# Will this change to a Trainium2 kernel pass its check?

The kernel runs 3 model parts in a row (dcn, ernie, nllbd) on the 8 cores of one Trainium2 chip. It is written with Tile and Bass and kept as a source tree under src/, which a build step joins into one file. The check builds it, runs it in the instruction-level simulator with the race detector on, and compares the outputs with a reference. The source before the change passes.

## The change

~~~diff
--- a/src/common/kit.py
+++ b/src/common/kit.py
@@ -17,7 +17,7 @@
         self.model.bank_of = self.arena.bank_of
         self.flags: set[str] = set()
         self.chain = None
-        self.left: dict[str, float] = {}
+        self.ranks: dict[str, int] = {}
         self.stream, self.pipeline = Stream(self, loads), Pipeline(self)
         self.sb, self.ring = self.arena.sb, self.arena.ring
         self.exchanges: dict[str, float] = {}
@@ -35,7 +35,7 @@
         self.log.append((stage, self.model.now))
         self.stream.pump()
     def stage(self, name: str, groups):
-        self.chain.left = self.left.get(name, self.chain.left)
+        self.chain.rank = self.ranks.get(name, self.chain.rank)
         self.enter(name)
         yield from groups
         self.flags.add(name)
--- a/src/common/weave.py
+++ b/src/common/weave.py
@@ -9,9 +9,8 @@
         except StopIteration as end:
             return end.value
 class Chain:
-    def __init__(self, name: str, groups):
-        self.name, self.groups, self.done, self.group = name, groups, False, None
-        self.left = 0.0
+    def __init__(self, name: str, groups, rank: int):
+        self.name, self.groups, self.rank, self.done, self.group = name, groups, rank, False, None
     def trace(self) -> None:
         self.group = next(self.groups, None)
         self.done = self.group is None
@@ -28,13 +27,13 @@
     for chain in chains:
         trace(chain)
     while any(not c.done for c in chains):
-        waiting = sorted(((c.start(model, kit.flags), -c.left, i) for i, c in enumerate(chains) if not c.done))
-        start, left, i = waiting[0]
+        waiting = sorted(((c.start(model, kit.flags), -c.rank, i) for i, c in enumerate(chains) if not c.done))
+        start, rank, i = waiting[0]
         chain = chains[i]
         assert start < float("inf"), [(c.name, c.group) for c in chains]
         engine, *rest = chain.group
         if engine != AFTER:
-            rivals = [w for w in waiting if w[1] < left and chains[w[2]].group[0] != AFTER]
+            rivals = [w for w in waiting if w[1] < rank and chains[w[2]].group[0] != AFTER]
             for other_start, _, j in sorted(rivals, key=lambda w: w[1]):
                 patience = min(PATIENCE, rest[0]) if chains[j].group[0] == engine else SAME
                 if other_start < start + patience:
--- a/src/schedule.py
+++ b/src/schedule.py
@@ -21,13 +21,10 @@
     "ernie.hT.all.a": 8.5, "ernie.osum.in.a": 6.0, "ernie.h2T.all.a": 6.0, "ernie.part.in.a": 5.0,
     "nllbd.in": 5.0, "nllbd.mix.own": 4.5, "nllbd.mix.cross": 4.5, "nllbd.part.in": 4.0,
 }
-LEFT = {
-    "ernie.norm": 200, "nllbd.mem": 90, "ernie.qkv.a": 100, "ernie.attn.a": 99, "ernie.o.a": 98, "ernie.x1.a": 78, "ernie.up.a": 70,
-    "ernie.out.a": 60, "nllbd.in": 56, "nllbd.qkv": 48, "nllbd.attn": 46, "nllbd.o": 38, "nllbd.cq": 33, "nllbd.cattn": 30,
-    "nllbd.co": 22, "nllbd.up": 18, "nllbd.down": 14, "nllbd.out": 7,
-    "ernie.attn.e": 95, "ernie.attn.b": 94, "ernie.attn.c": 85, "ernie.x1.b": 75, "ernie.x1.c": 60, "ernie.out.b": 20, "ernie.out.c": 14,
-    "nllbd.ckv": 40, "ernie.qkv.e": 96, "ernie.qkv.b": 97, "ernie.qkv.c": 90, "ernie.o.b": 84, "ernie.o.c": 72, "ernie.up.b": 54,
-    "ernie.down.b": 44, "ernie.up.c": 38, "ernie.down.c": 30,
+RANKS = {
+    **{f"ernie.{name}": 8 for name in ("attn.e", "attn.b", "attn.c", "x1.b", "x1.c", "out.b", "out.c")},
+    **{f"ernie.{name}": 6 for name in ("qkv.e", "qkv.b", "qkv.c", "o.b", "o.c")},
+    **{name: 3 for name in ("nllbd.ckv", "ernie.up.b", "ernie.down.b", "ernie.up.c", "ernie.down.c")},
 }
 def run(tc, ins, outs) -> None:
     with tc.sbuf_pool(name="sbuf", bufs=1) as sbuf, tc.psum_pool(name="psum", bufs=1) as psum, tc.manual_schedule():
@@ -38,13 +35,11 @@
         with exchange.opened(kit, landings) as kit.net:
             dcn(kit)
             kit.exchanges, kit.outputs = EXCHANGES, make_outputs(kit)
-            kit.left = LEFT
-            weave(kit, [Chain("long", long_chain(kit)), Chain("heavy", heavy_chain(kit)), Chain("light", light_chain(kit))])
+            kit.ranks = RANKS
+            weave(kit, [Chain("long", long_chain(kit), 5), Chain("heavy", heavy_chain(kit), 8), Chain("light", light_chain(kit), 6)])
             kit.enter("end.fill")
-            kit.outputs["out1.c"].send()
-            kit.outputs["out1.c"].own()
+            kit.outputs["out1.c"].finish(fence=True)
             nllbd_leave.finish(kit)
-            kit.outputs["out1.c"].finish(fence=True)
         kit.enter("end")
         print("LOG", kit.model.free[PE], [(n, round(t, 1)) for n, t in kit.log])
 def make_outputs(kit) -> dict:
@@ -155,6 +150,9 @@
     for name in ("out1.e", "out1.b"):
         kit.outputs[name].finish()
     yield from stage("ernie.out.c", ernie_leave.run(kit, low, C))
+    yield POOL, 0.1
+    kit.outputs["out1.c"].send()
+    kit.outputs["out1.c"].own()
 def light_chain(kit):
     ring, stage, landed = kit.ring(3, 3), kit.stage, kit.net.landed
     yield AFTER, "nllbd.mem"
~~~

## Review

The diff replaces LEFT's priorities with ranks in src/schedule.py and moves the send and own of out1.c into the heavy chain. This look reads src/schedule.py from line 108 onward to ask which chains release and claim tiles, and which stage flags they wait on.

~~~text
$ cat -n src/schedule.py | sed -n '108,187p'
108	    yield from stage("ernie.x1.a", oproj.norm(kit, high, A))
109	    yield PE, 0.2
110	    kit.vec.turn("nllbd.norms", high)
111	    yield from stage("ernie.up.a", mlp.up(kit, high, A))
112	    yield from stage("ernie.down.a", mlp.down(kit, high, A))
113	    y0.own()
114	    yield from stage("ernie.out.a", ernie_leave.run(kit, high, A))
115	    yield from stage("nllbd.in", nllbd_enter.send(kit))
116	    yield from nllbd_enter.begin(kit)
117	    yield from narrow.norm(kit, high, kit.sb("nllbd.in"), "a", parts=2)
118	    yield from stage("nllbd.qkv", narrow.qkv(kit, high))
119	    yield from stage("nllbd.attn", attend.own(kit, high))
120	    banks = yield from residual.begin(kit, high, "o")
121	    yield from stage("nllbd.o", residual.run(kit, banks, "o", kit.sb("nllbd.in")))
122	    yield from stage("nllbd.cq", narrow.norm(kit, high, kit.sb("nllbd.x"), "c"))
123	    yield from narrow.cross_q(kit, high)
124	    yield AFTER, "nllbd.ckv"
125	    yield from stage("nllbd.cattn", attend.cross(kit, high))
126	    banks = yield from residual.begin(kit, high, "co")
127	    yield from stage("nllbd.co", residual.run(kit, banks, "co", kit.sb("nllbd.x")))
128	    yield from stage("nllbd.up", narrow.norm(kit, high, kit.sb("nllbd.x"), "m"))
129	    yield from nllbd_mlp.up(kit, high)
130	    yield from stage("nllbd.down", nllbd_mlp.down(kit, high))
131	    y0.finish()
132	    y1a.own()
133	    y1a.finish()
134	    ps = yield from nllbd_leave.begin(kit, high)
135	    yield from stage("nllbd.out", nllbd_leave.run(kit, ps))
136	def heavy_chain(kit):
137	    low, stage, landed = kit.ring(0, 3), kit.stage, kit.net.landed
138	    rings = kit.ring(0, 2), kit.ring(2, 1), kit.ring(2, 1)
139	    yield AFTER, "ernie.qkv.e"
140	    yield from stage("ernie.attn.e", attention.attend(kit, "e", (1,), *rings))
141	    yield AFTER, "ernie.qkv.b"
142	    yield from stage("ernie.attn.b", attention.attend(kit, "b", (2, 3), *rings))
143	    yield AFTER, "ernie.qkv.c"
144	    yield from stage("ernie.attn.c", attention.attend(kit, "c", (4, 5), *rings))
145	    for c in (B, C):
146	        yield from landed(f"ernie.osum.in.{c.name}")
147	        yield from stage(f"ernie.x1.{c.name}", oproj.norm(kit, low, c))
148	    yield from landed("ernie.part.in.b")
149	    yield from stage("ernie.out.b", ernie_leave.run(kit, low, B))
150	    for name in ("out1.e", "out1.b"):
151	        yield POOL, 0.1
152	        kit.outputs[name].send()
153	        kit.outputs[name].own()
154	    yield from landed("ernie.part.in.c")
155	    for name in ("out1.e", "out1.b"):
156	        kit.outputs[name].finish()
157	    yield from stage("ernie.out.c", ernie_leave.run(kit, low, C))
158	def light_chain(kit):
159	    ring, stage, landed = kit.ring(3, 3), kit.stage, kit.net.landed
160	    yield AFTER, "nllbd.mem"
161	    yield from stage("ernie.qkv.e", qkv.run(kit, ring, QUERIES["e"]))
162	    for name in "bc":
163	        yield from landed(f"ernie.hT.all.{name}")
164	        yield from stage(f"ernie.qkv.{name}", qkv.run(kit, ring, QUERIES[name]))
165	        if name == "b":
166	            yield from stage("nllbd.ckv", memory.products(kit, ring))
167	    for c in (B, C):
168	        yield AFTER, f"ernie.attn.{c.name}"
169	        yield from stage(f"ernie.o.{c.name}", oproj.run(kit, ring, c))
170	    for c in (B, C):
171	        yield from landed(f"ernie.h2T.all.{c.name}")
172	        yield from stage(f"ernie.up.{c.name}", mlp.up(kit, ring, c))
173	        yield from stage(f"ernie.down.{c.name}", mlp.down(kit, ring, c))
~~~

The lines show heavy_chain waiting on qkv.e, qkv.b and qkv.c flags, light_chain setting them, and part.in.b awaited before out1.e is sent. The next look follows kit.stage and kit.ring from the diff to src/common/kit.py, to ask how stages are ordered.

~~~text
$ cat -n src/common/kit.py | sed -n '1,75p'
1	from src.common.arena import Arena
2	from src.common.model import Model, Timed
3	from src.common.pipeline import Pipeline
4	from src.common.stream import Stream
5	SBUF_LIMIT = 207 * 1024
6	def whole(tensor):
7	    return tensor[tuple(slice(None) for _ in tensor.shape)]
8	class Kit:
9	    def __init__(self, tc, ins, outs, sbuf, psum, stages, slots, loads):
10	        self.model = Model()
11	        self.tc, self.nc = tc, Timed(tc.nc, self.model)
12	        self.ins = {name: whole(t) for name, t in ins.items()}
13	        self.outs = [whole(t) for t in outs]
14	        self.stages = {s.name for s in stages}
15	        self.entered: set[str] = set()
16	        self.arena = Arena(sbuf, psum, slots, stages, SBUF_LIMIT)
17	        self.model.bank_of = self.arena.bank_of
18	        self.flags: set[str] = set()
19	        self.chain = None
20	        self.left: dict[str, float] = {}
21	        self.stream, self.pipeline = Stream(self, loads), Pipeline(self)
22	        self.sb, self.ring = self.arena.sb, self.arena.ring
23	        self.exchanges: dict[str, float] = {}
24	        self.hooks: dict[str, list] = {}
25	        self.log: list[tuple[str, float]] = []
26	        self.rank = self.tc.nc.sync.partition_id()
27	        self.parity = self.rank % 2
28	        self.rank_dve = self.tc.nc.vector.partition_id()
29	        self.parity_dve = self.rank_dve % 2
30	        self.net = None
31	        self.vec = None
32	    def enter(self, stage: str) -> None:
33	        assert stage in self.stages, stage
34	        self.entered.add(stage)
35	        self.log.append((stage, self.model.now))
36	        self.stream.pump()
37	    def stage(self, name: str, groups):
38	        self.chain.left = self.left.get(name, self.chain.left)
39	        self.enter(name)
40	        yield from groups
41	        self.flags.add(name)
42	    def born(self, slot: str) -> bool:
43	        return self.arena.slots[slot].born in self.entered
44	    def event(self, name: str, inst=None) -> None:
45	        self.stream.event(name, inst)
~~~

The first look left open which memory the interleaved stages use, and which chains release it. This grep follows attend, qkv.run and kit.sb from the schedule lines to ask where SBUF tiles are placed, claimed, or given back across src/.

~~~text
$ grep -rnE 'bank_of|def (ring|sb|place|attend|run|claim|give|free|turn|take|put|finish|send|own)\b|flags|kit\.ring\(' src
src/ernie/rope.py:32:    def finish():
src/ernie/leave.py:5:def run(kit, ring, c):
src/ernie/enter.py:7:def run(kit, ring):
src/ernie/attention.py:16:def attend(kit, name: str, blocks, for_scores, for_turns, for_mix):
src/ernie/qkv.py:6:def run(kit, ring, q):
src/ernie/oproj.py:6:def run(kit, ring, c):
src/nllbd/leave.py:12:def run(kit, ps):
src/nllbd/leave.py:23:def finish(kit) -> None:
src/nllbd/enter.py:4:def send(kit):
src/nllbd/attend.py:35:def own(kit, ring):
src/nllbd/residual.py:18:def run(kit, banks: list, name: str, x):
src/schedule.py:32:def run(tc, ins, outs) -> None:
src/schedule.py:66:    turns = kit.ring(2, 4)
src/schedule.py:69:    tiles = cross.start(kit, kit.ring(0, 2))
src/schedule.py:72:    kit.vec.turn("dcn.cols", kit.ring(6, 1))
src/schedule.py:75:    deep.first(kit, kit.ring(2, 4))
src/schedule.py:77:    sums = deep.start_second(kit, kit.ring(2, 2))
src/schedule.py:79:    cross.run(kit, 1, pairs.banks(kit.ring(0, 2), 4))
src/schedule.py:82:    sums = deep.last(kit, kit.ring(4, 4))
src/schedule.py:84:    tail.cross(kit, kit.ring(0, 4))
src/schedule.py:88:    kit.vec.turn("ernie.cols", kit.ring(3, 1))
src/schedule.py:92:    high, stage, landed = kit.ring(6, 2), kit.stage, kit.net.landed
src/schedule.py:100:    yield from stage("ernie.norm", ernie_enter.run(kit, kit.ring(0, 4)))
src/schedule.py:101:    yield from rope.tables(kit, kit.ring(2, 2))
src/schedule.py:103:    kit.vec.turn("nllbd.turned", kit.ring(7, 1))
src/schedule.py:104:    yield from stage("nllbd.mem", memory.turned(kit, kit.ring(0, 2)))
src/schedule.py:137:    low, stage, landed = kit.ring(0, 3), kit.stage, kit.net.landed
src/schedule.py:138:    rings = kit.ring(0, 2), kit.ring(2, 1), kit.ring(2, 1)
src/schedule.py:159:    ring, stage, landed = kit.ring(3, 3), kit.stage, kit.net.landed
src/dcn/cross.py:14:def run(kit, layer: int, tiles: list) -> None:
src/dcn/tail.py:35:def finish(kit, sums) -> None:
src/common/model.py:23:        self.bank_of: dict[str, int] = {}
src/common/model.py:38:        if name in self.bank_of:
src/common/model.py:39:            base = self.bank_of[name] * BANK
src/common/model.py:51:    def put(self, table: dict, place, time: float, engine: str) -> None:
src/common/model.py:57:    def run(self, engine: str, took: float, outs: list, ins: list, columns_: tuple = ()) -> None:
src/common/mm.py:18:def turn(kit, ps, src, rows: int) -> None:
src/common/kit.py:17:        self.model.bank_of = self.arena.bank_of
src/common/kit.py:18:        self.flags: set[str] = set()
src/common/kit.py:41:        self.flags.add(name)
(56 lines in all)
~~~

The lines show rings (0,3), (3,3) and (6,2) for heavy, light and long; placement itself was not shown. This grep asks where slots, chain attributes, left and fence are set or read in src/.

~~~text
$ grep -rnE '\.left\b|\.chain\b|LEFT|\.born|\.dies|born=|class Slot|class Stage|fence|SLOTS|STAGES|Slot\(|Stage\(' src
src/ernie/plan.py:14:        Slot(at("raw"), (P, n), BF16, at("qkv"), at("qkv"), copies=3),
src/ernie/plan.py:15:        Slot(at("rope"), (P, n), BF16, at("qkv"), at("qkv"), copies=4),
src/ernie/plan.py:16:        *([Slot(at("vT"), (P, n), BF16, at("qkv"), at("qkv"))] if q.keys else []),
src/ernie/plan.py:21:        Slot(at("p"), (P, 1, keys * P), BF16, at("attn"), at("attn"), copies=3),
src/ernie/plan.py:22:        Slot(at("pT"), (P, keys, HEADS, P), BF16, at("attn"), at("attn"), copies=2),
src/ernie/plan.py:23:        Slot(at("sm"), (P, 3, 1), F32, at("attn"), at("attn"), copies=4),
src/ernie/plan.py:29:        Slot(at("mix"), (P, HEADS, CORES, c.share), BF16, first_mix, at("o")),
src/ernie/plan.py:30:        Slot(at("osum"), (P, CORES, KD, c.share), BF16, at("o"), at("x1")),
src/ernie/plan.py:31:        Slot(at("x1T"), (P, KD, c.share), F32, at("x1"), at("out")),
src/ernie/plan.py:32:        Slot(at("x1g"), (P, KD, c.share), F32, at("x1"), at("x1")),
src/ernie/plan.py:33:        Slot(at("sq"), (P, KD, c.share), BF16, at("x1"), at("x1")),
src/ernie/plan.py:34:        Slot(at("ms"), (c.share, 1), F32, at("x1"), at("x1")),
src/ernie/plan.py:35:        Slot(at("diag"), (c.share, c.share), F32, at("x1"), at("x1")),
src/ernie/plan.py:36:        Slot(at("h2T"), (P, KD, c.share), BF16, at("x1"), at("up")),
src/ernie/plan.py:37:        Slot(at("th"), (P, c.tokens), F32, at("up"), at("up"), copies=2),
src/ernie/plan.py:38:        Slot(at("act"), (P, c.tokens), F32, at("up"), at("up"), copies=2),
src/ernie/plan.py:39:        Slot(at("hidT"), (P, KH, c.tokens), BF16, at("up"), at("down")),
src/ernie/plan.py:40:        Slot(at("part"), (P, CORES, KD, c.share), BF16, at("down"), at("out")),
src/ernie/plan.py:41:        Slot(at("yT"), (P, KD, c.share), BF16, at("out"), at("out")),
src/ernie/plan.py:42:        Slot(at("y"), (c.share, D), BF16, at("out"), "end" if c is A else "end.fill"),
src/ernie/plan.py:45:    out = [Slot(f"ernie.hT.all.{name}", (P, CORES, KD, SHARE), BF16, born, f"ernie.qkv.{last}") for name, last in zip("abc", "ebc")]
src/ernie/plan.py:49:            Slot(at("osum.in"), (P, CORES, KD, c.share), BF16, born, at("x1")),
src/ernie/plan.py:50:            Slot(at("h2T.all"), (P, CORES, KD, c.share), BF16, born, at("up")),
src/ernie/plan.py:51:            Slot(at("part.in"), (P, CORES, KD, c.share), BF16, born, at("out")),
src/ernie/plan.py:59:        *(Slot(f"ernie.hT.{name}", (P, KD, SHARE), BF16, "ernie.norm", "ernie.attn.a") for name in "abc"[:PARTS]),
src/ernie/plan.py:60:        Slot("ernie.wq", (P, KD, HEADS * P), BF16, "dcn.in", qkv),
src/ernie/plan.py:61:        Slot("ernie.wk", (P, KD, P), BF16, "dcn.in", qkv),
src/ernie/plan.py:62:        Slot("ernie.wv", (P, KD, P), BF16, "dcn.in", qkv),
src/ernie/plan.py:63:        Slot("ernie.wo", (P, HEADS, D), BF16, "dcn.c2", f"ernie.o.{C.name}"),
src/ernie/plan.py:64:        Slot("ernie.wg", (P, KD, HIDDEN), BF16, "ernie.norm", f"ernie.up.{C.name}"),
src/ernie/plan.py:65:        Slot("ernie.wu", (P, KD, HIDDEN), BF16, "ernie.norm", f"ernie.up.{C.name}"),
src/ernie/plan.py:66:        Slot("ernie.wd", (P, KH, D), BF16, "dcn.c2", f"ernie.down.{C.name}"),
src/ernie/plan.py:67:        Slot("ernie.cs", (P, 2, BLOCKS, 64), BF16, "dcn.in", "ernie.norm"),
src/ernie/plan.py:68:        Slot("ernie.cs2", (P, 2, BLOCKS, 64, 2), BF16, "dcn.c2", "ernie.norm"),
src/ernie/plan.py:69:        Slot("ernie.cosT", (P, TOKENS), BF16, "ernie.norm", qkv),
src/ernie/plan.py:70:        Slot("ernie.sinT", (P, TOKENS), BF16, "ernie.norm", qkv),
src/ernie/plan.py:71:        Slot("ernie.y0T", (P, KD, MINE), BF16, "ernie.norm", f"ernie.x1.{C.name}"),
src/ernie/plan.py:72:        Slot("ernie.y0g", (P, KD, MINE), F32, "ernie.norm", "ernie.norm"),
src/ernie/plan.py:73:        Slot("ernie.junk", (P, HALF), BF16, "dcn.c2", "dcn.c2", copies=2),
src/ernie/plan.py:74:        Slot("ernie.ss", (P, 2), F32, "dcn.c2", "ernie.norm"),
(131 lines in all)
~~~

The lines answer that slots carry a birth and a death stage, but the output is cut short, so readers of left and fence beyond it were not shown. The next look opens the class named in src/common/kit.py:1 to ask whether slots are placed by a fixed stage list and what a mismatch with traced order does.

~~~text
$ cat -n src/common/arena.py | sed -n '1,80p'
1	from dataclasses import dataclass
2	from src.common.dims import BANK, BANKS, P, size_of
3	ALIGN = 32
4	MARGINS = ((16.0, 20.0), (12.0, 15.0), (8.0, 15.0), (5.0, 12.0), (1.0, 10.0))
5	@dataclass(frozen=True)
6	class Stage:
7	    name: str
8	    start: float
9	    end: float
10	    chain: int = 0
11	@dataclass(frozen=True)
12	class Slot:
13	    name: str
14	    shape: tuple
15	    dtype: object
16	    born: str
17	    dies: str
18	    copies: int = 1
19	    @property
20	    def stride(self) -> int:
21	        n = size_of(self.dtype)
22	        for d in self.shape[1:]:
23	            n *= d
24	        return -(-n // ALIGN) * ALIGN
25	    @property
26	    def nbytes(self) -> int:
27	        return self.stride * self.copies
28	def place(slots: list[Slot], stages: list[Stage], margins=MARGINS[-1]) -> tuple[dict[str, int], int]:
29	    near, far = margins
30	    at = {s.name: (i, s) for i, s in enumerate(stages)}
31	    life = {}
32	    for s in slots:
33	        (a, born), (b, dies) = at[s.born], at[s.dies]
34	        assert s.name not in life and born.start <= dies.end, s.name
35	        life[s.name] = (a, born, b, dies)
36	    def before(x, y) -> bool:
37	        (_, _, end, dies), (start, born, _, _) = x, y
38	        if dies.chain == born.chain:
39	            return end < start and dies.end + near <= born.start
40	        return dies.end + far <= born.start
41	    def apart(x, y) -> bool:
42	        return before(x, y) or before(y, x)
43	    done: list[tuple[int, int, tuple]] = []
44	    offsets = {}
45	    for slot in sorted(slots, key=lambda s: (-s.nbytes, life[s.name][0], life[s.name][2])):
46	        mine = life[slot.name]
47	        busy = sorted((lo, hi) for lo, hi, other in done if not apart(mine, other))
48	        start = 0
49	        for lo, hi in busy:
50	            if start + slot.nbytes <= lo:
51	                break
52	            start = max(start, hi)
53	        offsets[slot.name] = start
54	        done.append((start, start + slot.nbytes, mine))
55	    return offsets, max(hi for _, hi, _ in done)
56	class Ring:
57	    def __init__(self, arena: "Arena", first: int, count: int, more: tuple = ()):
58	        assert first + count <= BANKS
59	        self.arena, self.banks, self.count, self.turn = arena, [*range(first, first + count), *more], count + len(more), 0
60	    def next(self, shape, dtype, name: str = "ps"):
61	        nbytes = size_of(dtype)
62	        for d in shape[1:]:
63	            nbytes *= d
64	        wide = -(-nbytes // BANK)
65	        if self.turn % self.count + wide > self.count:
66	            self.turn = 0
67	        bank = self.banks[self.turn % self.count]
68	        self.turn = (self.turn + wide) % self.count
69	        return self.arena.bank(bank, shape, dtype, name)
70	class Arena:
71	    def __init__(self, sbuf, psum, slots: list[Slot], stages: list[Stage], limit: int):
72	        self.sbuf, self.psum = sbuf, psum
73	        self.slots = {s.name: s for s in slots}
74	        for margins in MARGINS:
75	            self.offsets, self.total = place(slots, stages, margins)
76	            if self.total <= limit:
77	                break
78	        assert self.total <= limit, f"the plan takes {self.total} bytes of a partition, {limit} are there"
79	        self.tiles: dict[tuple[str, int], object] = {}
80	        self.bank_of: dict[str, int] = {}
~~~

Lines 28 to 55 answer the question: offsets come from fixed Stage times, and slots of different chains may share bytes when those times are far enough apart, so a changed traced order is a hazard. This look reads the rest of the arena to ask what happens when a tile is opened over bytes of another.

~~~text
$ cat -n src/common/arena.py | sed -n '79,130p'
79	        self.tiles: dict[tuple[str, int], object] = {}
80	        self.bank_of: dict[str, int] = {}
81	    def sb(self, name: str, copy: int = 0):
82	        slot = self.slots[name]
83	        copy %= slot.copies
84	        if (name, copy) not in self.tiles:
85	            offset = self.offsets[name] + copy * slot.stride
86	            tile = self.sbuf.tile(list(slot.shape), slot.dtype, offset=offset, name=f"{name.replace('.', '_')}_{copy}")
87	            self.tiles[name, copy] = tile
88	        return self.tiles[name, copy]
89	    def bank(self, bank: int, shape, dtype, name: str):
90	        assert shape[0] <= P
91	        tile = self.psum.tile(list(shape), dtype, offset=bank * BANK, name=name)
92	        self.bank_of[tile[:].tensor.name] = bank
93	        return tile
94	    def ring(self, first: int, count: int, more: tuple = ()) -> Ring:
95	        return Ring(self, first, count, more)
~~~

Lines 81 to 88 answer that a tile is opened once at its fixed offset with no test of who else lies there. This grep asks for the fixed times and chains of the stages of plan.py, and for the other uses of left and fence that the cut output hid.

~~~text
$ grep -rnE '"(ernie\.)?(attn|qkv|up|down|out|x1|o|norm)\.?[abce]?", *-?[0-9]|nllbd\.[a-z]+", *[0-9]|STAGES|Stage\(|kit\.left|chain\.left|fence|born =|def at\(' src
src/nllbd/leave.py:25:    kit.nc.gpsimd.memset(kit.sb("fence")[:], 0.0)
src/schedule.py:34:        kit = Kit(tc, ins, outs, sbuf, psum, plan.STAGES, plan.slots(), plan.loads())
src/schedule.py:41:            kit.left = LEFT
src/schedule.py:47:            kit.outputs["out1.c"].finish(fence=True)
src/common/kit.py:38:        self.chain.left = self.left.get(name, self.chain.left)
src/common/outputs.py:22:    def finish(self, fence: bool = False) -> None:
src/common/outputs.py:26:        if fence:
src/common/outputs.py:27:            kit.nc.gpsimd.memset(kit.sb("fence")[:], 0.0)
src/common/consts.py:18:        Slot("fence", (1, 8), F32, first, last),
src/common/vectors.py:16:    def at(self) -> dict[str, int]:
src/common/exchange.py:28:        return self.kit.nc.gpsimd.tensor_copy(out=self.kit.sb("fence")[:1, :1], in_=some[:1, :1])
src/plan.py:9:    ("dcn.d3", 35, 40), ("dcn.c2", 39, 52), ("ernie.norm", 51, 63), ("nllbd.mem", 60, 66), ("ernie.qkv.a", 63, 75),
src/plan.py:10:    ("ernie.attn.a", 72, 79), ("ernie.o.a", 76, 82), ("ernie.x1.a", 79, 94), ("ernie.up.a", 91, 117),
src/plan.py:11:    ("ernie.down.a", 114, 123), ("ernie.out.a", 120, 134), ("nllbd.in", 131, 146), ("nllbd.qkv", 143, 156),
src/plan.py:12:    ("nllbd.attn", 153, 160), ("nllbd.o", 157, 170), ("nllbd.cq", 167, 178), ("nllbd.cattn", 175, 183),
src/plan.py:13:    ("nllbd.co", 180, 195), ("nllbd.up", 192, 201), ("nllbd.down", 198, 203), ("nllbd.out", 200, 206),
src/plan.py:17:    ("ernie.attn.e", 74, 88), ("ernie.attn.b", 85, 104), ("ernie.attn.c", 101, 119), ("ernie.x1.b", 116, 132),
src/plan.py:18:    ("ernie.x1.c", 129, 165), ("ernie.out.b", 162, 189), ("ernie.out.c", 186, 208), ("end.fill", 205, 206),
src/plan.py:21:    ("nllbd.ckv", 83, 84), ("ernie.qkv.e", 63, 77), ("ernie.qkv.b", 74, 97), ("ernie.qkv.c", 94, 104),
src/plan.py:22:    ("ernie.o.b", 101, 119), ("ernie.o.c", 116, 132), ("ernie.up.b", 129, 155), ("ernie.down.b", 152, 165),
src/plan.py:23:    ("ernie.up.c", 162, 176), ("ernie.down.c", 173, 206),
src/plan.py:25:STAGES = [Stage(*s, chain) for chain, stages in enumerate((LONG, HEAVY, LIGHT)) for s in stages]
~~~

src/plan.py:9-25 gives the times and three chains; the grep shows left used in src/common/kit.py:38 and src/schedule.py:41, with weave.py matched by no pattern. Hazards named: tiles whose fixed windows overlap under ranks, attention reading qkv before it is written, PSUM banks, and out1.c order. This look follows qkv.run from light_chain to ask what it writes and into which tiles.

~~~text
$ cat -n src/ernie/qkv.py | sed -n '1,60p'
1	from src.common.dims import ACT, BF16, CORES, F32, KD, P, SHARE
2	from src.common.mm import busy, in_units, turn
3	from src.common.model import DVE, PE, SCALAR, Emptied
4	from src.ernie import rope
5	from src.ernie.config import HEADS, SCALE
6	def run(kit, ring, q):
7	    nc, wq, v, every = kit.nc, kit.sb("ernie.wq"), kit.sb("ernie.v"), kit.sb(f"ernie.hT.all.{'abc'[q.part]}")
8	    qT, kT, wide = kit.sb("ernie.qT"), kit.sb("ernie.kT"), SHARE * CORES
9	    all_cols = slice(q.part * wide, (q.part + 1) * wide)
10	    def of_keys(k: int):
11	        tokens = every[:, :, k, :]
12	        return tokens.rearrange("p r (e u) -> p e r u", e=2) if q.part == 0 else tokens
13	    def project(weight, rhs, n: int):
14	        ps = ring.next((P, n), F32)
15	        yield from in_units(nc, ps, ps[:], [(weight[:, k, :], rhs(k)) for k in range(KD)], n)
16	        return ps
17	    of_queries = lambda k: every[:, :, k, q.start : q.start + q.share]
18	    heads = [(wq[:, :, m * P : (m + 1) * P], of_queries, q.cols, qT[:, m, q.cols], SCALE) for m in range(HEADS)]
19	    keys = [(kit.sb("ernie.wk")[:], of_keys, all_cols, kT[:, all_cols], 1.0)]
20	    finish = None
21	    for i, (weight, rhs, cols, out, scale) in enumerate(keys * q.keys + heads):
22	        n = cols.stop - cols.start
23	        ps = yield from project(weight, rhs, n)
24	        raw = kit.sb(f"ernie.raw.{q.name}", i)[:, :n]
25	        yield SCALAR, 0.35, ps[:]
26	        nc.scalar.activation(out=raw, in_=ps[:], func=ACT.Copy, scale=scale)
27	        if finish:
28	            yield from finish
29	        yield DVE, 0.4, raw
30	        finish = rope.turn_pairs(kit, ring, raw, out, cols, q.name, 2 * i)
31	    if q.keys:
32	        vT = kit.sb(f"ernie.vT.{q.name}")
33	        ps = yield from project(kit.sb("ernie.wv")[:], of_keys, wide)
34	        yield SCALAR, 0.38, ps[:]
35	        nc.scalar.copy(out=vT[:], in_=ps[:])
36	    yield from finish
37	    if q.keys:
38	        back = ring.next((P, 2, P), BF16)
39	        yield PE, busy(2, P), Emptied(back), vT[:]
40	        for j in range(2):
41	            turn(kit, back[:, j, :], vT[:, j * P : (j + 1) * P], P)
42	        yield DVE, 0.3, back[:]
43	        nc.vector.tensor_copy(out=v[:, 2 * q.part : 2 * q.part + 2, :], in_=back[:])
~~~

The lines answer that qkv.run writes qT, kT and v; in light_chain (schedule.py:160-161) qkv.e waits for the flag of nllbd.mem alone, with no landing of hT.all.a. Ranks put light's qkv.e at 6 above long's 5, so qkv.e and attn.e could run before qkv.a. This look asks what long does between nllbd.mem and qkv.a.

~~~text
$ cat -n src/schedule.py | sed -n '86,108p'
86	    rope.double(kit)
87	    warm(kit, 22)
88	    kit.vec.turn("ernie.cols", kit.ring(3, 1))
89	    kit.model.reset()
90	    tail.finish(kit, sums)
91	def long_chain(kit):
92	    high, stage, landed = kit.ring(6, 2), kit.stage, kit.net.landed
93	    y0, y1a = kit.outputs["out0"], kit.outputs["out1.a"]
94	    kit.hooks = {
95	        "ernie.osum.in.a": [lambda: ernie_enter.gather(kit, 2)],
96	        "ernie.h2T.all.a": [lambda: y0.send(1)],
97	        "nllbd.in": [lambda: y0.send(1)],
98	        "nllbd.mix.own": [lambda: y0.send(2), lambda: y1a.send(1)],
99	    }
100	    yield from stage("ernie.norm", ernie_enter.run(kit, kit.ring(0, 4)))
101	    yield from rope.tables(kit, kit.ring(2, 2))
102	    yield PE, 0.2
103	    kit.vec.turn("nllbd.turned", kit.ring(7, 1))
104	    yield from stage("nllbd.mem", memory.turned(kit, kit.ring(0, 2)))
105	    yield from stage("ernie.qkv.a", qkv.run(kit, high, QUERIES["a"]))
106	    yield from stage("ernie.attn.a", attention.attend(kit, "a", (0,), high, high, high))
107	    yield from stage("ernie.o.a", oproj.run(kit, high, A))
108	    yield from stage("ernie.x1.a", oproj.norm(kit, high, A))
~~~

Long shows qkv.a follows nllbd.mem at lines 104-105, and no flag shown orders it before light's qkv.e or heavy's attn.e; no landing is shown there either. The look follows attend from heavy_chain:140 to ask which key columns and v blocks attn.e reads, and whether any flag for qkv.a is awaited there.

~~~text
$ cat -n src/ernie/attention.py | sed -n '1,62p'
1	from src.common.dims import BF16, F32, HALF, P, spans
2	from src.common.mm import busy, turn
3	from src.common.model import DVE, PE, SCALAR, Emptied
4	from src.common.softmax import divide, peak, powers
5	from src.ernie.config import HEADS, home, keys_of
6	ONE = slice(0, 1)
7	def scores(kit, ps, head: int, block: int) -> None:
8	    nc, width, masks, kT = kit.nc, keys_of(block) * P, kit.sb("masks"), kit.sb("ernie.kT")
9	    q = kit.sb("ernie.qT")[:, head, block * P : (block + 1) * P]
10	    mask = (masks[:, 0::2, :], masks[:, 1:3, :])[block] if block < 2 else masks[:, 0, :]
11	    masked = slice(width - (2 * P if block < 2 else P), width)
12	    nc.tensor.matmul(ps[:, masked], lhsT=kit.sb("ident")[:], rhs=mask, start=True, stop=False)
13	    nc.tensor.matmul(ps[:, masked], lhsT=q, rhs=kT[:, masked], start=False, stop=True)
14	    for a, n in spans(masked.start, HALF):
15	        nc.tensor.matmul(ps[:, a : a + n], lhsT=q, rhs=kT[:, a : a + n], start=True, stop=True)
16	def attend(kit, name: str, blocks, for_scores, for_turns, for_mix):
17	    nc, v = kit.nc, kit.sb("ernie.v")
18	    tile = lambda part, i: kit.sb(f"ernie.{part}.{name}", i)
19	    def begin(i: int, block: int, head: int):
20	        width = keys_of(block) * P
21	        ps = for_scores.next((P, 1, width), F32)
22	        yield PE, busy(1, width + P), Emptied(ps), kit.sb("ernie.qT")[:, head, block * P : (block + 1) * P], kit.sb("ernie.kT")[:, :width]
23	        scores(kit, ps[:, 0, :], head, block)
24	        probs, stats = tile("p", i)[:, :, :width], tile("sm", i)
25	        yield DVE, 0.07 + width / 960, ps[:]
26	        peak(kit, ps, stats, ONE)
27	        yield SCALAR, 0.3 + width / 1200, stats[:, 0, :]
28	        powers(kit, ps, probs, stats, 0)
29	        return i, block, head, probs
30	    def turned(i: int, block: int, head: int, probs):
31	        yield DVE, 0.5, tile("sm", i)[:, 1, :]
32	        divide(kit, probs, tile("sm", i), ONE)
33	        n = keys_of(block)
34	        back = for_turns.next((P, n, P), BF16)
35	        yield PE, busy(n, P), Emptied(back), probs
36	        for k in range(n):
37	            turn(kit, back[:, k, :], probs[:, 0, k * P : (k + 1) * P], P)
38	        on_dve = head == 1 and block < 2
39	        yield (DVE if on_dve else SCALAR), 0.1 + n * P / 1200, back[:]
40	        copy = nc.vector.tensor_copy if on_dve else nc.scalar.copy
41	        copy(out=tile("pT", block)[:, :n, head, :], in_=back[:])
42	    def mixed(block: int):
43	        pT, n = tile("pT", block), keys_of(block)
44	        chunk, cores, cols = home(block)
45	        ps = for_mix.next((P, HEADS, P), F32)
46	        yield PE, busy(n, 2 * P), Emptied(ps), pT[:, :n, :, :], v[:, :n, :]
47	        for k in range(n):
48	            nc.tensor.matmul(ps[:], lhsT=v[:, k, :], rhs=pT[:, k, :, :], start=k == 0, stop=k == n - 1)
49	        yield DVE, 0.42, ps[:]
50	        out = kit.sb(f"ernie.mix.{chunk.name}")[:, :, cores, cols]
51	        nc.vector.tensor_copy(out=out, in_=ps[:].rearrange("p h (s q) -> p h s q", s=cores.stop - cores.start))
52	    before, to_mix = None, None
53	    units = [(block, head) for block in blocks for head in range(HEADS)]
54	    for i, unit in enumerate([*units, None]):
55	        this = (yield from begin(i, *unit)) if unit else None
56	        if before:
57	            yield from turned(*before)
58	        if to_mix is not None:
59	            yield from mixed(to_mix)
60	        to_mix = before[1] if before and before[2] == HEADS - 1 else None
61	        before = this
62	    yield from mixed(to_mix)
~~~

Lines 22 and 46 answer that attn.e reads kT from column 0 and v from block 0. This grep follows QUERIES, HEADS and PATIENCE to ask for their values.

~~~text
$ grep -rnE 'QUERIES|Query|keys: |^HEADS|HEADS =|HEADS,.* =|KD =|KD,.* =|PATIENCE|SAME|SHARE =|def keys_of|return .*block|"ernie\.(kT|v)"|def in_units|def busy' src
src/ernie/config.py:7:HEADS = 2
src/ernie/config.py:34:    keys: bool
src/ernie/config.py:39:QUERIES = {q.name: q for q in (Queries("a", 0, 0, 16, True), Queries("e", 0, 16, 16, False), Queries("b", 1, 0, 32, True), Queries("c", 2, 0, 32, True))}
src/ernie/config.py:40:def keys_of(block: int) -> int:
src/ernie/config.py:41:    return max(2, block + 1)
src/ernie/config.py:44:        return (A, B)[block], slice(0, CORES), slice(0, SHARE // 2)
src/ernie/config.py:47:    return (B, cores, slice(16, 48)) if block < 4 else (C, cores, slice(0, 32))
src/ernie/plan.py:6:from src.ernie.config import A, BLOCKS, C, CHUNKS, HEADS, HIDDEN, MINE, PARTS, QUERIES, TOKENS
src/ernie/plan.py:18:def attention_slots(name: str, keys: int) -> list[Slot]:
src/ernie/plan.py:56:    out = [slot for q in QUERIES.values() for slot in query_slots(q)] + [slot for c in CHUNKS for slot in chunk_slots(c)]
src/ernie/plan.py:77:        Slot("ernie.kT", (P, TOKENS), BF16, "ernie.qkv.a", attn),
src/ernie/plan.py:78:        Slot("ernie.v", (P, BLOCKS, P), BF16, "ernie.qkv.a", attn),
src/ernie/attention.py:8:    nc, width, masks, kT = kit.nc, keys_of(block) * P, kit.sb("masks"), kit.sb("ernie.kT")
src/ernie/attention.py:17:    nc, v = kit.nc, kit.sb("ernie.v")
src/ernie/attention.py:22:        yield PE, busy(1, width + P), Emptied(ps), kit.sb("ernie.qT")[:, head, block * P : (block + 1) * P], kit.sb("ernie.kT")[:, :width]
src/ernie/attention.py:29:        return i, block, head, probs
src/ernie/qkv.py:7:    nc, wq, v, every = kit.nc, kit.sb("ernie.wq"), kit.sb("ernie.v"), kit.sb(f"ernie.hT.all.{'abc'[q.part]}")
src/ernie/qkv.py:8:    qT, kT, wide = kit.sb("ernie.qT"), kit.sb("ernie.kT"), SHARE * CORES
src/nllbd/config.py:4:HEADS = 2
src/schedule.py:14:from src.ernie.config import A, B, C, QUERIES
src/schedule.py:105:    yield from stage("ernie.qkv.a", qkv.run(kit, high, QUERIES["a"]))
src/schedule.py:161:    yield from stage("ernie.qkv.e", qkv.run(kit, ring, QUERIES["e"]))
src/schedule.py:164:        yield from stage(f"ernie.qkv.{name}", qkv.run(kit, ring, QUERIES[name]))
src/common/mm.py:4:def busy(count: int, columns: int) -> float:
src/common/mm.py:11:def in_units(nc, ps, out, pairs, columns: int, unit: float = 0.6, first: bool = True, last: bool = True):
src/common/outputs.py:5:    return kit.nc.dram_tensor(name.replace(".", "_"), [blocks, CORES, rows, D], BF16)[:, :, :, :]
src/common/dims.py:5:SHARE = 32
src/common/dims.py:8:KD = D // P
src/common/weave.py:3:PATIENCE = 0.3
src/common/weave.py:4:SAME = 0.12
src/common/weave.py:39:                patience = min(PATIENCE, rest[0]) if chains[j].group[0] == engine else SAME
~~~

config.py:39 answers that query a alone of part 0 has keys True, with e False, and weave.py:3-4 gives the patience values 0.3 and 0.12. The diff's Chain.start decides whether an unwritten kT or v holds a chain back. This grep asks how src/common computes that start and ready time.

~~~text
$ grep -rnE 'inf"|def (start|ready|when|at|trace|wait|seen|latest)|\.get\(|max\(|AFTER|return |for .*(place|_columns|columns)|not in|self\.(free|wrote|table|read)' src/common
src/common/model.py:10:    return isinstance(x, bass.AP)
src/common/model.py:15:    return n
src/common/model.py:19:    def when_free(self, model) -> float:
src/common/model.py:20:        return model.when_read(self.tile)
src/common/model.py:26:        self.free = dict.fromkeys(ENGINES, 0.0)
src/common/model.py:28:        self.read: dict[str, list] = {}
src/common/model.py:40:            return "psum", base + lo * size, base + hi * size
src/common/model.py:41:        return name, lo * size, hi * size
src/common/model.py:45:        times = [t + (SYNC if who != engine else 0.0) for a, b, t, who in table.get(key, ()) if a < hi and lo < b]
src/common/model.py:46:        return max(times, default=0.0)
src/common/model.py:47:    def when_written(self, ap) -> float:
src/common/model.py:48:        return self._last(self.written, self._where(ap))
src/common/model.py:49:    def when_read(self, ap) -> float:
src/common/model.py:50:        return self._last(self.read, self._where(ap))
src/common/model.py:53:        rest = [x for x in table.get(key, ()) if not (lo <= x[0] and x[1] <= hi and x[2] <= time)]
src/common/model.py:59:        start = self.free[engine]
src/common/model.py:60:        for place in ins:
src/common/model.py:61:            start = max(start, self._last(self.written, place, engine))
src/common/model.py:62:        for place in outs:
src/common/model.py:63:            start = max(start, self._last(self.written, place, engine), self._last(self.read, place, engine))
src/common/model.py:66:        end = self.free[engine] = start + took
src/common/model.py:67:        for place in ins:
src/common/model.py:68:            self.put(self.read, place, end, engine)
src/common/model.py:69:        for place in outs:
src/common/model.py:73:        return sum(n * (min(end, until) - max(start, since)) / (end - start) for start, end, n in self.matmuls if end > since)
src/common/model.py:76:        took = passes * max(LEAST, n * (FAST if self.work(start) >= BAR else SLOW))
src/common/model.py:78:        return took
src/common/model.py:80:    source = next((kwargs[k] for k in ("in_", "in0") if is_ap(kwargs.get(k))), out)
src/common/model.py:81:    sources = [kwargs[k] for k in ("in_", "in0", "in1") if is_ap(kwargs.get(k))]
src/common/model.py:84:        return 0.6 if kwargs.get("op") == "pow" or name == "tensor_tensor" else 0.12
src/common/model.py:88:        extra = 0.09 * is_ap(kwargs.get("bias")) + 0.1 * is_ap(kwargs.get("scale")) + 0.09 * is_ap(kwargs.get("accum_out"))
src/common/model.py:89:        return (0.06 if narrow and psum else 0.17) + n / 1200 + extra
src/common/model.py:91:        return 0.16 if name == "reciprocal" else 0.27
src/common/model.py:94:            return 0.14 + n / (1920 if narrow else 960)
src/common/model.py:95:        return 0.2 + n / (3840 if narrow else 1920)
src/common/model.py:97:        return 0.08 + n / 1920
src/common/model.py:98:    return (0.07 if name == "tensor_reduce" else 0.15) + n / 960
src/common/model.py:105:            return call
src/common/model.py:108:            out = kwargs.get("out", args[0] if args else None)
src/common/model.py:110:                outs = [x for x in (out, kwargs.get("accum_out")) if is_ap(x)]
(117 lines in all)
~~~

The model answers the question: lines 45-46 give 0.0 where no write is recorded, so an unwritten kT or v holds no chain back in those lines; Chain.start itself was not opened. The out1.c order and the byte overlaps remain open. The run is to show whether attn.e really reads kT or v before qkv.a writes them.

## Verdict

1. The change gives long rank 5, heavy 8, light 6; before, LEFT gave qkv.a 100, qkv.e 96 and attn.e 95. It also moves the send and own of out1.c into heavy.
2. Query a of part 0 carries the keys, e does not (config.py:39). qkv.a writes kT (qkv.py:19) and, last, v (line 43). attn.e covers block 1, whose keys_of is 2 (config.py:41), so it reads kT from column 0 (attention.py:13-22) and v blocks 0 and 1 (line 46).
3. Before attn.e, heavy_chain waits for the flag of qkv.e alone (schedule.py:139); qkv.a runs in long (line 105). The order of qkv.a's kT and v before attn.e therefore rested on modelled start times and priorities, not on a flag.
4. Light may now overtake long: qkv.e has two head projections, qkv.a a key, two heads and v. An unwritten range gives time 0.0 (model.py:45-46), so it likely does not delay attn.e.
5. This weighs most: attn.e is likely traced ahead of the writes, giving a read of unwritten SBUF. The exact times were not worked out.
6. Rings (0,3), (3,3) and (6,2) keep the three chains on separate banks after nllbd.mem. Still open: SBUF bytes shared by stage times (arena.py:36-40), and the out1.c and nllbd_leave order, whose bodies were not read.

Forecast: bad read.

## The check

~~~text
tile_stack_dcn_ernie_nllbd.py: 43 modules, 1935 lines
E   concourse.bass_interp.WorkerFailure: Worker process crashed during simulation: 1 (exit code 1), 2 (exit code 1), 3 (exit code 1), 4 (exit code 1), 5 (exit code 1), 6 (exit code 1), 7 (exit code 1), 8 (exit code 1)
E   Worker 1 raised RuntimeError: Attempt to read data for sbuf tensor ernie_kT_0_4054 (id: 103) accessed memory that's potentially conflicting with
E     - dcn_h2T_0_3207 (debug: Some(OpDebugInfo(OpDebugInfoData { op_name: None, tensorizer_id: None, filename: Some("tile_stack_dcn_ernie_nllbd.py"), lineno: Some(111), bass_funcname: Some("common_arena__Arena.sb"), kernel_name: Some("test_tile_stack_dcn_ernie_nllbd:timed_kernel"), 
E    [len(self.mem_ids) = 233]
E   caused by RuntimeError: in instruction I-4106: OpDebugInfo(OpDebugInfoData { op_name: None, tensorizer_id: None, filename: Some("tile_stack_dcn_ernie_nllbd.py"), lineno: Some(228), bass_funcname: Some("common_model__Engine.__getattr__.<locals>.timed"), kernel_name: Some("test_tile_stack_dcn_ernie_nllbd:timed_kernel"), 
E   (The other workers' errors are in this exception's `raised`, and on stderr.)
1 failed
~~~

## Finding the cause

The run answers the question in part: a read through ernie_kT meets bytes of dcn_h2T, so kT was read before its own write. Which chain read it is not shown. This grep follows the LOG print to ask when qkv.a, qkv.e and attn.e were entered in the changed build.

~~~text
$ grep -rnE 'LOG|I-4106|ernie\.qkv\.a' check.log
18:RuntimeError: in instruction I-4106: OpDebugInfo(OpDebugInfoData { op_name: None, tensorizer_id: None, filename: Some("tile_stack_dcn_ernie_nllbd.py"), lineno: Some(228), bass_funcname: Some("common_model__Engine.__getattr__.<locals>.timed"), kernel_name: Some("test_tile_stack_dcn_
38:RuntimeError: in instruction I-4106: OpDebugInfo(OpDebugInfoData { op_name: None, tensorizer_id: None, filename: Some("tile_stack_dcn_ernie_nllbd.py"), lineno: Some(228), bass_funcname: Some("common_model__Engine.__getattr__.<locals>.timed"), kernel_name: Some("test_tile_stack_dcn_
58:RuntimeError: in instruction I-4106: OpDebugInfo(OpDebugInfoData { op_name: None, tensorizer_id: None, filename: Some("tile_stack_dcn_ernie_nllbd.py"), lineno: Some(228), bass_funcname: Some("common_model__Engine.__getattr__.<locals>.timed"), kernel_name: Some("test_tile_stack_dcn_
78:RuntimeError: in instruction I-4106: OpDebugInfo(OpDebugInfoData { op_name: None, tensorizer_id: None, filename: Some("tile_stack_dcn_ernie_nllbd.py"), lineno: Some(228), bass_funcname: Some("common_model__Engine.__getattr__.<locals>.timed"), kernel_name: Some("test_tile_stack_dcn_
98:RuntimeError: in instruction I-4106: OpDebugInfo(OpDebugInfoData { op_name: None, tensorizer_id: None, filename: Some("tile_stack_dcn_ernie_nllbd.py"), lineno: Some(228), bass_funcname: Some("common_model__Engine.__getattr__.<locals>.timed"), kernel_name: Some("test_tile_stack_dcn_
118:RuntimeError: in instruction I-4106: OpDebugInfo(OpDebugInfoData { op_name: None, tensorizer_id: None, filename: Some("tile_stack_dcn_ernie_nllbd.py"), lineno: Some(228), bass_funcname: Some("common_model__Engine.__getattr__.<locals>.timed"), kernel_name: Some("test_tile_stack_dcn
138:RuntimeError: in instruction I-4106: OpDebugInfo(OpDebugInfoData { op_name: None, tensorizer_id: None, filename: Some("tile_stack_dcn_ernie_nllbd.py"), lineno: Some(228), bass_funcname: Some("common_model__Engine.__getattr__.<locals>.timed"), kernel_name: Some("test_tile_stack_dcn
158:RuntimeError: in instruction I-4106: OpDebugInfo(OpDebugInfoData { op_name: None, tensorizer_id: None, filename: Some("tile_stack_dcn_ernie_nllbd.py"), lineno: Some(228), bass_funcname: Some("common_model__Engine.__getattr__.<locals>.timed"), kernel_name: Some("test_tile_stack_dcn
194:E   caused by RuntimeError: in instruction I-4106: OpDebugInfo(OpDebugInfoData { op_name: None, tensorizer_id: None, filename: Some("tile_stack_dcn_ernie_nllbd.py"), lineno: Some(228), bass_funcname: Some("common_model__Engine.__getattr__.<locals>.timed"), kernel_name: Some("test_
~~~

The lines printed here show I-4106 again and no stage times. This look turns to line 6 of the log for the later stages, since plan.py's fixed times share bytes between chains.

~~~text
$ cat -n check.log | sed -n '6,6p'
(not printed)
~~~

A flag wait on qkv.a in heavy_chain is a candidate cure. This look asks how the changed weave treats an AFTER group, in a chain of higher rank.

~~~text
$ cat -n src/common/weave.py | sed -n '1,55p'
1	from src.common.model import is_ap
2	AFTER = "after"
3	PATIENCE = 0.3
4	SAME = 0.12
5	def straight(groups):
6	    while True:
7	        try:
8	            next(groups)
9	        except StopIteration as end:
10	            return end.value
11	class Chain:
12	    def __init__(self, name: str, groups, rank: int):
13	        self.name, self.groups, self.rank, self.done, self.group = name, groups, rank, False, None
14	    def trace(self) -> None:
15	        self.group = next(self.groups, None)
16	        self.done = self.group is None
17	    def start(self, model, flags: set) -> float:
18	        engine, *rest = self.group
19	        if engine == AFTER:
20	            return 0.0 if rest[0] in flags else float("inf")
21	        return max([model.free[engine]] + [model.when_written(x) if is_ap(x) else x.when_free(model) for x in rest[1:]])
22	def weave(kit, chains: list[Chain]) -> None:
23	    model = kit.model
24	    def trace(chain: Chain) -> None:
25	        kit.chain = chain
26	        chain.trace()
27	    for chain in chains:
28	        trace(chain)
29	    while any(not c.done for c in chains):
30	        waiting = sorted(((c.start(model, kit.flags), -c.rank, i) for i, c in enumerate(chains) if not c.done))
31	        start, rank, i = waiting[0]
32	        chain = chains[i]
33	        assert start < float("inf"), [(c.name, c.group) for c in chains]
34	        engine, *rest = chain.group
35	        if engine != AFTER:
36	            rivals = [w for w in waiting if w[1] < rank and chains[w[2]].group[0] != AFTER]
37	            for other_start, _, j in sorted(rivals, key=lambda w: w[1]):
38	                patience = min(PATIENCE, rest[0]) if chains[j].group[0] == engine else SAME
39	                if other_start < start + patience:
40	                    start, chain = other_start, chains[j]
41	                    break
42	            model.now = start
43	        trace(chain)
~~~

Lines 19-20 answer that an AFTER group starts only once its flag is set and otherwise has infinite start; line 21 gives an unwritten kT no such hold. Bytes shared under plan.py's times and the moved out1.c send remain open. The patch asks whether a flag wait on qkv.a cures the read of kT.

The message names a read through ernie_kT that met bytes of dcn_h2T. Key columns of part 0 are written by qkv.run with query a alone (config.py:39, qkv.py:19), in long_chain (schedule.py:105). attn.e reads kT from column 0 (attention.py:13, 22), and heavy_chain waited on the flag of qkv.e alone. An unwritten input counts as ready at time 0.0 (model.py:45-46, weave.py:21), so scores were likely traced before the keys. Before, qkv.a had 100, above 96 for qkv.e and 95 for attn.e; now long has 5, under 6 for light and 8 for heavy, which likely set this off.

~~~diff
--- a/src/schedule.py
+++ b/src/schedule.py
@@ -131,6 +131,7 @@
 def heavy_chain(kit):
     low, stage, landed = kit.ring(0, 3), kit.stage, kit.net.landed
     rings = kit.ring(0, 2), kit.ring(2, 1), kit.ring(2, 1)
+    yield AFTER, "ernie.qkv.a"
     yield AFTER, "ernie.qkv.e"
     yield from stage("ernie.attn.e", attention.attend(kit, "e", (1,), *rings))
     yield AFTER, "ernie.qkv.b"
~~~

The read of ernie_kT before its write should be gone, since attn.e cannot be traced until the flag of qkv.a is set. A pass is likely; a later conflict between chains that share bytes under the fixed stage times of plan.py stays possible.

~~~text
tile_stack_dcn_ernie_nllbd.py: 43 modules, 1936 lines
Relative error of output 0 in the simulator: 3.301e-03
Relative error of output 1 in the simulator: 4.540e-03
Relative error of output 2 in the simulator: 5.549e-03
1 passed
~~~

## Why

In src/schedule.py, long_chain runs qkv.a, which writes the part 0 columns of ernie.kT (src/ernie/qkv.py:19), while heavy_chain runs attn.e, which reads kT from column 0 (src/ernie/attention.py:13-22). Before attn.e, heavy waited for the flag of qkv.e alone, an unwritten range counts as ready at 0.0 (src/common/model.py:45-46), and the new ranks put long at 5, below light at 6 and heavy at 8. The failing run named a read of ernie_kT that met bytes of dcn_h2T. Adding only the wait for qkv.a gave a pass, with the ranks and the moved out1.c send kept. The printed lines do not show which source call made the failing read. In these runs attn.e depended on keys written in another chain: LEFT's priorities passed without a flag wait on qkv.a, the ranks failed without it and passed with it.

Read before the verdict: src/schedule.py:108-187, src/common/kit.py:1-75, src/common/arena.py:1-80, src/common/arena.py:79-130, src/ernie/qkv.py:1-60, src/schedule.py:86-108, src/ernie/attention.py:1-62.
